# Will this change to a Trainium2 kernel pass its check?

The kernel runs 3 model parts in a row (gte, moonl, ernie) on the 8 cores of one Trainium2 chip. It is written with Tile and Bass and kept as a source tree under src/, which a build step joins into one file. The check builds it, runs it in the instruction-level simulator with the race detector on, and compares the outputs with a reference. The source before the change passes.

## The change

~~~diff
--- a/src/schedule.py
+++ b/src/schedule.py
@@ -29,13 +29,12 @@
 from src.moonl import rows as m_rows
 def loads(k):
     s, gate = k.s, stream.gate
-    values = e_loads.values(k)
-    items = g_loads.own(k) + g_loads.up_w(k) + g_loads.down_w(k) + m_loads.queries(k)
-    items += [gate(s.s_mix, 2 * SENT)] + m_loads.latent(k)
-    items += [gate(s.s_x1, 3 * SENT)] + m_loads.out_w(k) + m_loads.gate_up_w(k)
-    items += [gate(s.s_part, 3 * SENT), gate(s.dn, 4)] + e_loads.keys(k)
-    items += [gate(s.s_lat, 4 * SENT)] + m_loads.down_w(k) + e_loads.small(k) + e_loads.gate_w(k)
-    items += [gate(s.s_mmix, SENT)] + values
+    items = g_loads.own(k) + g_loads.up_w(k) + g_loads.down_w(k) + m_loads.queries(k) + m_loads.latent(k)
+    items += [gate(s.s_mix, 2 * SENT)] + m_loads.out_w(k)
+    items += [gate(s.s_x1, 3 * SENT)] + m_loads.gate_up_w(k) + m_loads.down_w(k)
+    items += [gate(s.s_part, 3 * SENT), gate(s.dn, 4)] + e_loads.keys(k) + e_loads.gate_w(k)
+    items += [gate(s.s_lat, 4 * SENT)] + e_loads.small(k)
+    items += [gate(s.vp, 4)] + e_loads.values(k)
     items += [gate(s.s_h2, 3 * SENT)] + e_loads.queries(k)
     items += [gate(s.kev_a, 8), gate(s.kev_d, 9)] + e_loads.out_w(k)
     items += [gate(s.s_mpart, 3 * SENT), gate(s.s_y, SENT)] + e_loads.up_w(k)
~~~

## Review

The change reorders the load stream in src/schedule.py: gates move, s_mmix is dropped and vp is introduced as a gate. What do the first 80 lines of src/schedule.py show of the load order and of its surroundings?

~~~text
$ cat -n src/schedule.py | sed -n '1,80p'
1	from types import SimpleNamespace
2	from src.common import arena, attention, consts, params, sems, stream
3	from src.common import exchange, warm
4	from src.common.exchange import FIRST_GOT, SENT
5	from src.ernie import attn as e_attn
6	from src.ernie import keys as e_keys
7	from src.ernie import loads as e_loads
8	from src.ernie import mlp as e_mlp
9	from src.ernie import oproj as e_oproj
10	from src.ernie import plan as e_plan
11	from src.ernie import qkv as e_qkv
12	from src.gte import attn as g_attn
13	from src.gte import loads as g_loads
14	from src.gte import mlp as g_mlp
15	from src.gte import oproj as g_oproj
16	from src.gte import plan as g_plan
17	from src.gte import qkv as g_qkv
18	from src.gte import rows as g_rows
19	from src.gte import turn as g_turn
20	from src.moonl import attn as m_attn
21	from src.moonl import inp as m_inp
22	from src.moonl import lift as m_lift
23	from src.moonl import loads as m_loads
24	from src.moonl import mlp as m_mlp
25	from src.moonl import oproj as m_oproj
26	from src.moonl import plan as m_plan
27	from src.moonl import proj as m_proj
28	from src.moonl import reorder as m_reorder
29	from src.moonl import rows as m_rows
30	def loads(k):
31	    s, gate = k.s, stream.gate
32	    values = e_loads.values(k)
33	    items = g_loads.own(k) + g_loads.up_w(k) + g_loads.down_w(k) + m_loads.queries(k)
34	    items += [gate(s.s_mix, 2 * SENT)] + m_loads.latent(k)
35	    items += [gate(s.s_x1, 3 * SENT)] + m_loads.out_w(k) + m_loads.gate_up_w(k)
36	    items += [gate(s.s_part, 3 * SENT), gate(s.dn, 4)] + e_loads.keys(k)
37	    items += [gate(s.s_lat, 4 * SENT)] + m_loads.down_w(k) + e_loads.small(k) + e_loads.gate_w(k)
38	    items += [gate(s.s_mmix, SENT)] + values
39	    items += [gate(s.s_h2, 3 * SENT)] + e_loads.queries(k)
40	    items += [gate(s.kev_a, 8), gate(s.kev_d, 9)] + e_loads.out_w(k)
41	    items += [gate(s.s_mpart, 3 * SENT), gate(s.s_y, SENT)] + e_loads.up_w(k)
42	    return items
43	def sp(k):
44	    nc, s = k.nc, k.s
45	    first = g_loads.inputs(k) + g_loads.out_w(k) + g_loads.gate_w(k)
46	    stream.issue(k, first, window=sems.RING)
47	    k.pid = nc.sync.partition_id()
48	    rest = loads(k)
49	    k.at = stream.places(first + rest)
50	    stream.issue(k, rest, len(first))
51	    for arrived, n, done in ((s.l0, 2, s.done0), (s.l1, 4, s.done1)):
52	        nc.sync.wait_ge(s.rw, n)
53	        nc.sync.wait_ge(arrived, FIRST_GOT)
54	        nc.sync.nop().then_inc(done, 1)
55	def pool(k):
56	    nc, s = k.nc, k.s
57	    consts.pool(k)
58	    g_qkv.pool_fill(k)
59	    g_qkv.pool(k, k.g.wkh, k.g.wk, "wk")
60	    g_turn.pool(k)
61	    g_qkv.pool(k, k.g.wqh, k.g.wq, "wq")
62	    exchange.hello(k)
63	    consts.pool_loads(k)
64	    attention.pool(k, k.ga)
65	    g_attn.pool(k)
66	    g_oproj.pool(k)
67	    m_reorder.pool(k)
68	    g_mlp.pool(k)
69	    m_inp.pool(k)
70	    m_proj.pool(k)
71	    m_lift.pool(k)
72	    g_rows.pool(k)
73	    attention.pool(k, k.ma)
74	    e_mlp.clear(k)
75	    m_attn.pool(k)
76	    m_oproj.pool(k)
77	    m_mlp.pool(k)
78	    m_rows.pool(k)
79	    e_oproj.pool(k)
80	    e_mlp.pool(k)
~~~

What do lines 81 to 160 of src/schedule.py show of the order in which the stages run on each engine?

~~~text
$ cat -n src/schedule.py | sed -n '81,160p'
81	    for sem, sends in ((s.s_mpart, 3), (s.s_y, 1), (s.sent, 7)):
82	        nc.gpsimd.wait_ge(sem, sends * SENT)
83	def pe(k):
84	    k.pid_pe = k.nc.tensor.partition_id()
85	    k.nc.tensor.wait_ge(k.s.ones, 1)
86	    warm.keep(k, 6, 7)
87	    g_turn.pe(k, (0, 1, 2))
88	    g_turn.pe_biases(k)
89	    g_qkv.pe(k, 0)
90	    g_turn.pe(k, (3, 4))
91	    g_turn.pe_tables(k)
92	    g_qkv.pe(k, 1)
93	    g_qkv.pe(k, 2)
94	    g_qkv.pe_values(k)
95	    g_attn.pe(k, k.ga)
96	    g_turn.pe_own(k)
97	    params.pe(k)
98	    g_oproj.pe(k)
99	    g_mlp.pe(k)
100	    m_inp.pe(k)
101	    m_proj.pe(k)
102	    g_rows.pe(k)
103	    e_keys.pe(k)
104	    m_lift.pe(k)
105	    m_attn.pe(k, k.ma)
106	    m_oproj.pe(k)
107	    m_mlp.pe(k)
108	    m_rows.pe(k)
109	    e_qkv.pe(k)
110	    e_attn.pe(k)
111	    e_oproj.pe(k)
112	    e_mlp.pe(k)
113	    e_mlp.finish_pe(k)
114	def act(k):
115	    consts.act_loads(k)
116	    k.nc.scalar.preload_act_table_set("natural_log_exp_and_others")
117	    g_turn.act(k)
118	    g_qkv.act(k)
119	    attention.act(k, k.ga)
120	    g_turn.act_own(k)
121	    g_oproj.act(k)
122	    g_mlp.act(k)
123	    m_inp.act(k)
124	    m_proj.act(k)
125	    e_keys.act(k)
126	    m_lift.act(k)
127	    attention.act(k, k.ma)
128	    m_oproj.act(k)
129	    m_mlp.act(k)
130	    m_rows.act(k)
131	    e_qkv.act(k)
132	    e_attn.act(k)
133	    e_oproj.act(k)
134	    e_mlp.act(k)
135	    e_mlp.finish_act(k)
136	def dve(k):
137	    k.pid_dve = k.nc.vector.partition_id()
138	    g_turn.dve(k)
139	    g_qkv.dve(k)
140	    attention.dve(k, k.ga)
141	    params.dve(k)
142	    g_oproj.dve(k)
143	    g_mlp.dve(k)
144	    m_inp.dve(k)
145	    m_proj.dve(k)
146	    g_rows.dve(k)
147	    e_keys.dve(k)
148	    m_lift.dve(k)
149	    attention.dve(k, k.ma)
150	    m_oproj.dve(k)
151	    m_mlp.dve(k)
152	    m_rows.dve(k)
153	    e_qkv.dve(k)
154	    m_rows.dve_land(k)
155	    e_attn.dve(k)
156	    e_oproj.dve(k)
157	    e_mlp.dve(k)
158	    e_mlp.finish_dve(k)
159	def run(tc, ins, outs):
160	    nc = tc.nc
~~~

The lines of src/schedule.py so far did not show the ernie memory plan. At which offsets does src/ernie/plan.py place the tiles that the ernie loads fill?

~~~text
$ cat -n src/ernie/plan.py | sed -n '1,21p'
1	from src.common.arena import END, KB, W0, W1, W2, W3, stack
2	from src.common.isa import BF, F32, P
3	from src.moonl import plan as moonl
4	LATER = moonl.KEEP["latA"][0]
5	KEEP = {**stack(LATER, LATER + 2 * KB, ("h2R", (24, 1024), BF)), **stack(LATER + 2 * KB, LATER + 5 * KB, ("parts", (P, 8, 192), BF)), **stack(LATER + 5 * KB, LATER + 6 * KB, ("x2A", (P, 8, 24), F32))}
6	KEYS = stack(W0, W1, ("kc", (P, 6, 11, 128), BF), ("ewg", (P, 8, 384), BF))
7	CACHE = stack(W3, W3 + 34 * KB, ("kT", (P, 66, 128), BF), ("vc", (P, 6, 11, 128), BF))
8	PROJ = stack(W3 + 34 * KB, END, ("ewq", (P, 8, 1024), BF))
9	SMALL = stack(W2 + 22 * KB + 512, W3, ("ewk", (P, 8, 128), BF), ("ewv", (P, 8, 128), BF), ("ewd", (P, 3, 1024), BF))
10	OUT = stack(W0, W0 + 17 * KB, ("ewo", (P, 8, 1024), BF))
11	MLP = stack(W2, W3, ("ewu", (P, 8, 384), BF))
12	PARTNER = stack(moonl.BASE, moonl.ACT["x2"][0], ("x6", (P, 2, 8, 3), BF), ("xoR", (P, 8, 3), F32))
13	ACTS = stack(
14	    moonl.ACT["x2"][0], moonl.ACT["mact"][0],
15	    ("esq", (P, 2, 8, 3), BF), ("exg", (P, 2, 8, 3), F32), ("ers", (P, 6), F32), ("eh6", (P, 2, 8, 3), BF), ("qk", (P, 10, 6), F32), ("et", (P, 9, 6), F32), ("eq6", (P, 9, 6), BF),
16	    ("m1", (P, 48), F32), ("m2", (P, 48), F32), ("m3", (48, 1), F32), ("dg", (48, 48), BF), ("pT", (P, 11, 48), BF), ("pn", (P, 48), F32), ("pvn", (P, 48), F32), ("tot", (P, 48), F32),
17	    ("emix", (P, 48), BF), ("xoS", (P, 8, 3), F32), ("ex2", (P, 8, 3), F32), ("esq2", (P, 8, 3), BF), ("exg2", (P, 8, 3), F32), ("ers2", (P, 3), F32), ("eh2", (P, 8, 3), BF), ("h2A", (P, 8, 24), BF),
18	    ("eact", (P, 72), F32), ("ehid", (P, 3, 24), BF), ("epart", (P, 192), BF), ("yT", (P, 8, 24), BF),
19	)
20	ROWS = {**stack(moonl.ACT["mhid"][0], moonl.ACT["mpart"][0], ("erows", (24, 1024), BF)), **stack(moonl.ACT["mact"][0] + 2 * KB, moonl.ACT["mhid"][0], ("hrow", (3, 1024), BF))}
21	PLAN = {**KEEP, **KEYS, **CACHE, **PROJ, **SMALL, **OUT, **MLP, **PARTNER, **ACTS, **ROWS}
~~~

The lines of src/schedule.py so far did not show the moonl memory plan. At which offsets does src/moonl/plan.py place the tiles that the moonl loads fill?

~~~text
$ cat -n src/moonl/plan.py | sed -n '1,23p'
1	from src.common.arena import ACTS, ACTS_END, END, KB, LAND, LAND_END, W1, W2, W3, stack
2	from src.common.isa import BF, F32, P
3	KEEP = stack(LAND + 16 * KB, LAND_END, ("land1", (64, 8, 1024), BF), ("latA", (P, 8, 2, 64), BF), ("krA", (96, 8, 64), BF), ("qA", (96, 8, 128), BF))
4	MLP = {**stack(W1, W2, ("mwd", (P, 6, 1024), BF)), **stack(W2, W3, ("mwg", (P, 8, 704), BF), ("mwu", (P, 8, 704), BF))}
5	OUT = stack(W3 + 34 * KB, END, ("mwo", (P, 8, 1024), BF))
6	IN = stack(W3, W3 + 34 * KB, ("wq9", (P, 9, 12, 128), BF), ("wkv", (P, 8, 288), BF), ("lift", (P, 2, 2, 128), BF), ("tab", (64, 2, 16), BF), ("tab8", (64, 2, 8, 16), BF))
7	BASE = ACTS + 1920 + 960 + 1536
8	ATT = stack(
9	    BASE, ACTS_END,
10	    ("msq", (P, 6, 64), BF), ("mxg", (P, 8, 64), F32), ("mrs", (P, 64), F32), ("h", (P, 8, 64), BF), ("csT", (P, 2, 64), BF), ("qn", (P, 8, 64), BF), ("qr", (P, 2, 2, 64), BF),
11	    ("mt", (P, 4, 2, 64), F32), ("kt", (64, 4, 16), F32), ("ss", (64, 1), F32), ("junk", (64, 256), BF), ("lat", (64, 256), BF), ("kr", (64, 32), BF), ("latT", (P, 2, 64), BF),
12	    ("krT", (96, 64), BF), ("latP", (P, 2, 512), BF), ("mq", (P, 2, 512), BF), ("mk", (P, 2, 512), BF), ("mv", (P, 4, 2, 65), BF), ("mpT", (P, 2, 4, 512), BF),
13	    ("mdiag", (P, 8, 128), BF), ("mmx", (P, 8), F32), ("mrc", (P, 2, 4), F32), ("mix", (P, 4, 128), BF),
14	)
15	ACT = stack(
16	    BASE, ACTS_END,
17	    ("mixR", (64, 8, 128), BF), ("x2", (P, 8, 64), F32), ("xg2", (P, 8, 64), F32), ("rs2", (P, 64), F32), ("h2", (P, 4, 8, 64), BF),
18	    ("mact", (P, 2, 512), F32), ("mhid", (P, 6, 256), BF), ("mpart", (P, 3, 512), BF), ("mrecv", (P, 3, 512), BF), ("y1T", (P, 8, 64), BF),
19	)
20	LATE = {**stack(ACT["xg2"][0], ACT["rs2"][0], ("mu", (P, 512), F32)), **stack(ACT["mact"][0], ACT["mhid"][0], ("mrows", (64, 1024), BF)),
21	        **stack(ACT["mpart"][0], ACT["mrecv"][0], ("sq2", (P, 8, 64), BF)), **stack(ACT["mrecv"][0], ACT["y1T"][0], ("mixT", (P, 8, 64), BF))}
22	ACT_END = ACT["y1T"][0] + 1024
23	PLAN = {**KEEP, **MLP, **OUT, **IN, **ATT, **ACT, **LATE}
~~~

The plans place vc at bytes 16896 to 33792 above W3, over wq9, wkv, lift, tab and tab8. Two hazards are open: the vp count and the lost s_mmix. Who touches vp, s_mmix, dn, s_x1, s_mix, s_lat and s_part?

~~~text
$ grep -rnE '\b(vp|s_mmix|dn|s_x1|s_mix|s_lat|s_part)\b' src
src/gte/mlp.py:37:    dve.wait_ge(s.dn, 4)
src/gte/mlp.py:44:        exchange.to_die(k, [(x, g.psum[:, x - 1], g.part[:, x - 1], arrived)], s.s_part)
src/gte/attn.py:47:        exchange.to_all(k, k.g.recv[24 * part : 24 + 16 * part], k.g.mix[64 * part : 64 * part + 64, 0:x], k.s.xa, k.s.s_mix, "rearrange",
src/gte/qkv.py:42:        last.then_inc(s.vp, 1)
src/gte/qkv.py:53:        act.wait_ge(s.vp, i + 1)
src/gte/oproj.py:54:    exchange.to_die(k, [(x, g.x1T[:, x], g.x1T[:, 0], s.xx1) for x in range(1, 4)], s.s_x1)
src/moonl/proj.py:67:    for sem, sends in ((s.s_mix, 2), (s.s_x1, 3), (s.s_part, 3)):
src/moonl/proj.py:70:    exchange.to_all(k, m.krA[64:96], m.krT[64:96, :], s.xk, s.s_lat, "repeat", "R p f -> S p R f")
src/moonl/proj.py:72:    exchange.to_all(k, m.latA[:].rearrange("p r t n -> p r (t n)"), m.latT[:].rearrange("p t n -> p (t n)"), s.xl, s.s_lat, "repeat", "R p f -> S p R f")
src/moonl/proj.py:74:    exchange.to_all(k, m.qA[0:64], m.qn[:], s.xn, s.s_lat, "rearrange", "R (h d) S n -> S d R (h n)", h=2)
src/moonl/proj.py:76:    exchange.to_all(k, m.qA[64:96], m.qr[:].rearrange("p x h n -> p x (h n)"), s.xr, s.s_lat, "rearrange", "R (S d) x c -> S (x d) R c", d=16)
src/moonl/mlp.py:29:    dve.wait_ge(s.dn, 8)
src/moonl/attn.py:46:    k.nc.gpsimd.wait_ge(k.s.s_lat, 4 * SENT)
src/moonl/attn.py:48:    exchange.to_all(k, m.mixR[:], m.mix[:], k.s.xm, k.s.s_mmix, "rearrange", "R (S i) b n -> S (b i) R n", i=16)
src/moonl/lift.py:20:    last.then_inc(s.vp, 1)
src/moonl/lift.py:37:    dve.wait_ge(s.vp, 4)
src/schedule.py:34:    items += [gate(s.s_mix, 2 * SENT)] + m_loads.latent(k)
src/schedule.py:35:    items += [gate(s.s_x1, 3 * SENT)] + m_loads.out_w(k) + m_loads.gate_up_w(k)
src/schedule.py:36:    items += [gate(s.s_part, 3 * SENT), gate(s.dn, 4)] + e_loads.keys(k)
src/schedule.py:37:    items += [gate(s.s_lat, 4 * SENT)] + m_loads.down_w(k) + e_loads.small(k) + e_loads.gate_w(k)
src/schedule.py:38:    items += [gate(s.s_mmix, SENT)] + values
src/common/mlp.py:44:    last.then_inc(s.dn, 1)
src/common/mlp.py:48:        act.wait_ge(s.dn, d0 + x)
src/common/sems.py:5:    "qk", "raw", "rp", "vp", "vv",
src/common/sems.py:8:    "mtd", "op", "gt", "up", "ga", "hd", "dn", "pt", "su",
src/common/sems.py:13:    "s_mix", "s_x1", "s_part", "s_lat", "s_mmix", "s_h2", "s_mpart", "s_y",
~~~

The grep showed vp incremented at src/gte/qkv.py line 42 and src/moonl/lift.py line 20, and src/moonl/lift.py line 37 waiting for 4. Does a count of 4 mean that every PE read of m.lift has ended?

~~~text
$ cat -n src/moonl/lift.py | sed -n '1,48p'
1	from src.common.exchange import GOT
2	from src.common.stream import landed
3	def blocks(ap):
4	    return ap.rearrange("p (b r i) -> p b r i", b=4, r=8)
5	def from_cores(ap):
6	    return ap.rearrange("p r (b i) -> p b r i", b=4)
7	def pe(k):
8	    pe, m, s = k.nc.tensor, k.m, k.s
9	    landed(k, pe, "mlift")
10	    pe.wait_ge(s.lp, 2)
11	    for h in range(2):
12	        for t in range(2):
13	            last = pe.matmul(k.bank.f32(h, 512, rows=(0, 64)), m.lift[:, t, h, 0:64], m.latP[:, t, :], start=t == 0, stop=t == 1)
14	        last.then_inc(s.kn, 1)
15	    pe.wait_ge(s.qx, 1)
16	    for b in range(4):
17	        for t in range(2):
18	            last = pe.matmul(k.bank.f32(2, 512)[:, 128 * b : 128 * b + 128].rearrange("p (h e) -> p h e", h=2), m.latP[:, t, b * 128 : b * 128 + 128],
19	                             m.lift[:, t, :, 64:128], start=t == 0, stop=t == 1)
20	    last.then_inc(s.vp, 1)
21	def act(k):
22	    act, m, s = k.nc.scalar, k.m, k.s
23	    for h in range(2):
24	        act.wait_ge(s.kn, h + 1)
25	        act.copy(m.mk[0:64, h, :], k.bank.f32(h, 512, rows=(0, 64))).then_inc(s.ke, 1)
26	    act.wait_ge(s.xn, GOT)
27	    act.wait_ge(s.xr, GOT)
28	    act.copy(blocks(m.mq[0:96, 1]), from_cores(m.qA[:, :, 64:128])).then_inc(s.qo_a, 1)
29	def dve(k):
30	    dve, m, s = k.nc.vector, k.m, k.s
31	    dve.wait_ge(s.xl, GOT)
32	    for t in range(2):
33	        dve.tensor_copy(blocks(m.latP[:, t]), from_cores(m.latA[:, :, t])).then_inc(s.lp, 1)
34	    dve.wait_ge(s.xn, GOT)
35	    dve.wait_ge(s.xr, GOT)
36	    dve.tensor_copy(blocks(m.mq[0:96, 0]), from_cores(m.qA[:, :, 0:64])).then_inc(s.qo_d, 1)
37	    dve.wait_ge(s.vp, 4)
38	    dve.tensor_copy(m.mv[:, :, :, 0:64], k.bank.f32(2, 512).rearrange("p (b h e) -> p b h e", b=4, h=2)).then_inc(s.vv, 1)
39	def pool(k):
40	    pool, m, s = k.nc.gpsimd, k.m, k.s
41	    pool.memset(m.mv[:, :, :, 64:65], 1.0).then_inc(s.ones, 1)
42	    pool.wait_ge(s.ones, 3)
43	    for t in (m.mq, m.mk):
44	        pool.memset(t[96:128], 0.0).then_inc(s.ones, 1)
45	    pool.wait_ge(s.ones, 5)
46	    pool.wait_ge(s.xk, GOT)
47	    for h in range(2):
48	        pool.tensor_copy(blocks(m.mk[64:96, h]), from_cores(m.krA[64:96])).then_inc(s.ko, 1)
~~~

The grep showed vp incremented at src/gte/qkv.py line 42 with waits for i + 1 at line 53. How many increments does g_qkv.pe_values give vp?

~~~text
$ cat -n src/gte/qkv.py | sed -n '28,90p'
28	            last = pe.matmul(block_bank(k, b, part), w[:, t, part, :], g.xT[:, t, cols], start=t == 0, stop=t == 5)
29	        last.then_inc(s.qk, 1)
30	def pe_values(k):
31	    pe, g, s = k.nc.tensor, k.g, k.s
32	    landed(k, pe, "wv")
33	    landed(k, pe, "bv")
34	    pe.wait_ge(s.tab, 2)
35	    for i, (_, tiles) in enumerate(VBANKS):
36	        if i == 2:
37	            pe.wait_ge(s.raw, 1)
38	        for j, tile in enumerate(tiles):
39	            pe.matmul(v_bank(k, i)[:, j], k.c.ones[0:1, :], g.bv[:], start=True, stop=False)
40	            for t in range(6):
41	                last = pe.matmul(v_bank(k, i)[:, j], g.xT[:, t, tile * 128 : tile * 128 + 128], g.wv[:, t, :], start=False, stop=t == 5)
42	        last.then_inc(s.vp, 1)
43	def act(k):
44	    act, g, s = k.nc.scalar, k.g, k.s
45	    act.wait_ge(s.par, 1)
46	    for b in range(3):
47	        for part in range(2):
48	            act.wait_ge(s.qk, 2 * b + part + 1)
49	            j = 2 * part + (b < 2)
50	            act.activation(g.raw[:, b, part, :], block_bank(k, b, part), ACT.Identity, bias=k.c.qkb[:, j : j + 1]).then_inc(s.raw, 1)
51	    act.wait_ge(s.ones, 2)
52	    for i, (_, tiles) in enumerate(VBANKS):
53	        act.wait_ge(s.vp, i + 1)
54	        act.copy(g.v[:, tiles[0] : tiles[-1] + 1, :, 0:64], v_bank(k, i).rearrange("p t (h d) -> p t h d", h=3)).then_inc(s.vv, 1)
55	def rotate(k, b, out, cols):
56	    dve, g, s = k.nc.vector, k.g, k.s
57	    both = lambda ap: spread(ap, 1, 2)
58	    dve.wait_ge(s.rp, 4 * b)
59	    dve.wait_ge(s.raw, 2 * b + 2)
60	    x = g.raw[:, b]
61	    dve.tensor_tensor(g.t[:, 1][0:64], x[64:128], both(g.sinT[64:128, cols]), op=ALU.mult).then_inc(s.rp, 1)
62	    dve.tensor_tensor(g.t[:, 1][64:128], x[0:64], both(g.sinT[0:64, cols]), op=ALU.mult).then_inc(s.rp, 1)
63	    dve.tensor_tensor(g.t[:, 0], x, both(g.cosT[:, cols]), op=ALU.mult).then_inc(s.rp, 1)
64	    dve.wait_ge(s.rp, 4 * b + 3)
65	    dve.tensor_tensor(out, g.t[:, 0], g.t[:, 1], op=ALU.add).then_inc(s.rp, 1)
66	def dve(k):
67	    dve, g, s = k.nc.vector, k.g, k.s
68	    dve.wait_ge(s.tab, 2)
69	    for b in range(2):
70	        cols = slice(320 * b, 320 * b + 320)
71	        rotate(k, b, g.kk[:, :, cols], cols)
72	    rotate(k, 2, g.q[:], bass.ds(k.pid_dve % 2 * 320, 320))
73	    dve.wait_ge(s.rp, 12)
74	    for j, (out, cols) in enumerate(((slice(0, 320), slice(0, 320)), (slice(320, 384), slice(256, 320)), (slice(384, 640), slice(0, 256)))):
75	        dve.tensor_scalar(g.qm[:, out], g.q[:, 0, cols], k.c.pick[:, min(j, 1) : min(j, 1) + 1], None, op0=ALU.mult).then_inc(s.rp, 1)
76	def pool(k, dst, src, name):
77	    pool, s = k.nc.gpsimd, k.s
78	    rows = dst[:].rearrange("p t b (x h d) -> p t b x h d", x=2, h=2)
79	    cols = src[:].rearrange("p t (h x d) -> p t h x d", h=3, x=2)
80	    landed(k, pool, name)
81	    for x in range(2):
82	        pool.tensor_copy(rows[:, :, 0, x], cols[:, :, 0:2, x]).then_inc(s.wh, 1)
83	        pool.tensor_copy(rows[:, :, 1, x, 0], cols[:, :, 2, x]).then_inc(s.wh, 1)
84	def pool_fill(k):
85	    g = k.g
86	    for w in (g.wkh, g.wqh):
87	        k.nc.gpsimd.memset(w[:].rearrange("p t b (x h d) -> p t b x h d", x=2, h=2)[:, :, 1, :, 1], 0.0)
88	    k.nc.gpsimd.memset(g.diag[:, 7, :], 0.0)
89	    k.nc.gpsimd.memset(g.pT[:, :, :, 320:384], 1.0)
90	    k.nc.gpsimd.memset(g.v[:, :, :, 64:65], 1.0).then_inc(k.s.ones, 1)
~~~

The grep showed waits for s_mix, s_x1 and s_part at line 67 of src/moonl/proj.py. In what order do they and the reads of wq9, wkv and tab run, and which of them stand ahead of vp?

~~~text
$ cat -n src/moonl/proj.py | sed -n '1,76p'
1	from src.common import exchange
2	from src.common.consts import col
3	from src.common.exchange import SENT
4	from src.common.isa import ACT, ALU, cast, spread
5	from src.common.rope import rotate
6	from src.common.stream import landed
7	def pe(k):
8	    pe, m, s = k.nc.tensor, k.m, k.s
9	    landed(k, pe, "mwkv")
10	    pe.wait_ge(s.no, 4)
11	    for bank, cols in ((1, slice(0, 256)), (4, slice(256, 288))):
12	        ps = k.bank.f32(bank, cols.stop - cols.start, rows=(0, 64))
13	        for t in range(8):
14	            last = pe.matmul(ps, m.h[:, t, :], m.wkv[:, t, cols], start=t == 0, stop=t == 7)
15	        last.then_inc(s.lt, 1)
16	    pe.wait_ge(s.ro, 24)
17	    pr = k.bank.f32(3, 256).rearrange("p (j n) -> p j n", j=4)
18	    pn = k.bank.f32(2, 512).rearrange("p (j n) -> p j n", j=8)
19	    def tile(out, j):
20	        for t in range(8):
21	            last = pe.matmul(out, m.wq9[:, t, j, :], m.h[:, t, :], start=t == 0, stop=t == 7)
22	        return last
23	    for j in range(4):
24	        last = tile(pr[:, j, :], 8 + j)
25	    last.then_inc(s.qk, 1)
26	    for j in range(2):
27	        tile(pn[:, j, :], j)
28	    pe.wait_ge(s.rk, 6)
29	    pe.wait_ge(s.mtc, 1)
30	    pe.transpose(k.bank.bf(5, 64, rows=(64, 96)), m.kr[:], k.c.id[:64, :64]).then_inc(s.ltt, 1)
31	    pe.wait_ge(s.la, 4)
32	    for t in range(2):
33	        last = pe.transpose(k.bank.bf(6, 128)[:, 64 * t : 64 * t + 64], m.lat[:, t * 128 : t * 128 + 128], k.c.id[:64, :64])
34	    last.then_inc(s.ltt, 1)
35	    for j in range(2, 8):
36	        last = tile(pn[:, j, :], j)
37	    last.then_inc(s.qk, 1)
38	def act(k):
39	    act, m, s = k.nc.scalar, k.m, k.s
40	    act.wait_ge(s.lt, 1)
41	    act.activation(m.junk[:], k.bank.f32(1, 256, rows=(0, 64)), ACT.Square, accum_out=m.ss[:]).then_inc(s.la, 1)
42	    act.wait_ge(s.la, 1)
43	    act.activation(m.ss[:], m.ss[:], ACT.Ln, bias=k.c.eps[0:64, 1:2], scale=1.0 / 256).then_inc(s.la, 1)
44	    act.wait_ge(s.la, 2)
45	    act.activation(m.ss[:], m.ss[:], ACT.Exp, scale=-0.5).then_inc(s.la, 1)
46	    act.wait_ge(s.ltt, 1)
47	    act.copy(m.krT[64:96, :], k.bank.bf(5, 64, rows=(64, 96))).then_inc(s.lx, 1)
48	    act.wait_ge(s.qk, 8)
49	    act.copy(m.qn[:].rearrange("p j n -> p (j n)"), k.bank.f32(2, 512)).then_inc(s.qx, 1)
50	def dve(k):
51	    dve, m, s = k.nc.vector, k.m, k.s
52	    dve.wait_ge(s.lt, 2)
53	    pk = k.bank.f32(4, 32, rows=(0, 64))
54	    rotate(dve, s.rk, 0, (m.kr[:, 0:16], m.kr[:, 16:32]), pk[:, 0:16], pk[:, 16:32], m.tab[:, 0, :], m.tab[:, 1, :], [m.kt[:, j] for j in range(4)])
55	    dve.wait_ge(s.la, 3)
56	    dve.tensor_scalar(m.lat[:], k.bank.f32(1, 256, rows=(0, 64)), m.ss[:], None, op0=ALU.mult).then_inc(s.la, 1)
57	    dve.wait_ge(s.ltt, 2)
58	    pl = k.bank.bf(6, 128).rearrange("p (t n) -> p t n", t=2)
59	    dve.tensor_tensor(m.latT[:], pl, cast(col(k, "moonl_g_c"), 64), op=ALU.mult).then_inc(s.lz, 1)
60	    dve.wait_ge(s.qk, 7)
61	    dve.wait_ge(s.mtc, 1)
62	    halves = k.bank.f32(3, 256).rearrange("p (h x n) -> p h x n", h=2, x=2)
63	    cos, sin = (spread(m.csT[:, j], 1, 2) for j in range(2))
64	    rotate(dve, s.rq, 0, (m.qr[:, 0], m.qr[:, 1]), halves[:, :, 0], halves[:, :, 1], cos, sin, [m.mt[:, j] for j in range(4)])
65	def pool(k):
66	    pool, m, s = k.nc.gpsimd, k.m, k.s
67	    for sem, sends in ((s.s_mix, 2), (s.s_x1, 3), (s.s_part, 3)):
68	        pool.wait_ge(sem, sends * SENT)
69	    pool.wait_ge(s.lx, 1)
70	    exchange.to_all(k, m.krA[64:96], m.krT[64:96, :], s.xk, s.s_lat, "repeat", "R p f -> S p R f")
71	    pool.wait_ge(s.lz, 1)
72	    exchange.to_all(k, m.latA[:].rearrange("p r t n -> p r (t n)"), m.latT[:].rearrange("p t n -> p (t n)"), s.xl, s.s_lat, "repeat", "R p f -> S p R f")
73	    pool.wait_ge(s.qx, 1)
74	    exchange.to_all(k, m.qA[0:64], m.qn[:], s.xn, s.s_lat, "rearrange", "R (h d) S n -> S d R (h n)", h=2)
75	    pool.wait_ge(s.rq, 6)
76	    exchange.to_all(k, m.qA[64:96], m.qr[:].rearrange("p x h n -> p x (h n)"), s.xr, s.s_lat, "rearrange", "R (S d) x c -> S (x d) R c", d=16)
~~~

The moonl plan places tab and tab8 above W3. In what order do the Pool read of m.tab, the tab8 reads and their waits run in src/moonl/inp.py?

~~~text
$ cat -n src/moonl/inp.py | sed -n '1,34p'
1	from src.common import warm
2	from src.common.consts import col
3	from src.common.isa import ALU, cast, spread
4	from src.common.norms import rms_act, rms_dve, rms_pe
5	from src.common.stream import landed
6	TILES = [0, 1, 2, 3, 4, 5, 0, 1]
7	def x(k, first, last):
8	    return k.g.y0T[:, TILES[first] : TILES[last] + 1, 0:64]
9	def act(k):
10	    m = k.m
11	    k.nc.scalar.wait_ge(k.s.no, 3)
12	    rms_act(k, 2, 0, x(k, 0, 5), m.msq[:], m.mrs[:], k.bank.f32(0, 64), 8, k.c.eps[:, 1:2])
13	def pe(k):
14	    pe, m, s = k.nc.tensor, k.m, k.s
15	    pe.wait_ge(s.mt8, 1)
16	    pt = k.bank.bf(5, 128)
17	    for j in range(2):
18	        last = pe.transpose(pt[:, 64 * j : 64 * j + 64], m.tab8[:, j].rearrange("p r d -> p (r d)"), k.c.id[:64, :64])
19	    last.then_inc(s.mtp, 1)
20	    rms_pe(k, 2, 0, m.msq[:], k.bank.f32(0, 64), TILES)
21	    warm.keep(k, 5, 7)
22	def dve(k):
23	    dve, m, s = k.nc.vector, k.m, k.s
24	    gain = col(k, "moonl_g_a")
25	    dve.wait_ge(s.no, 3)
26	    dve.tensor_tensor(m.mxg[:, 0:6], x(k, 0, 5), cast(gain[:, 0:6], 64), op=ALU.mult)
27	    dve.tensor_tensor(m.mxg[:, 6:8], x(k, 6, 7), cast(gain[:, 6:8], 64), op=ALU.mult).then_inc(s.ng, 1)
28	    dve.wait_ge(s.mtp, 1)
29	    dve.tensor_copy(m.csT[:].rearrange("p j n -> p (j n)"), k.bank.bf(5, 128)).then_inc(s.mtc, 1)
30	    rms_dve(k, 2, 0, m.mxg[:], m.mrs[:], m.h[:])
31	def pool(k):
32	    pool, m, s = k.nc.gpsimd, k.m, k.s
33	    landed(k, pool, "mtab")
34	    pool.tensor_copy(m.tab8[:], spread(m.tab[:], 2, 8)).then_inc(s.mt8, 1)
~~~

Lines 7 to 20 of src/moonl/lift.py put the vp increment after every PE read of m.lift there. Open: s_mmix has lost its waiter. How does to_all in exchange.py use the send semaphore?

~~~text
$ cat -n src/common/exchange.py | sed -n '1,36p'
1	from concourse.replica_groups import PhysicalAddress, get_dma_mask_from_physical, get_hbm_peer, logical_to_physical_core_id
2	ARMS = 128
3	SENT = 16
4	FIRST_BITS = {1: 16, 2: 16, 3: 16, 4: 8, 5: 8, 6: 8, 7: 8}
5	FIRST_GOT = sum(FIRST_BITS.values())
6	GOT = 16
7	def to_all(k, dst, src, arrived, sent, kind, pattern, **sizes):
8	    k.nc.gpsimd.remote_dma_broadcast_einops(dst, src, remote_sem=arrived, local_sem=sent, sizes=sizes or None, **{kind: pattern})
9	def hello(k):
10	    k.nc.gpsimd.wait_ge(k.s.ones, 2)
11	    to_all(k, k.c.hello[:], k.c.zero[0:16, 0:16], k.s.hi, k.s.sent, "repeat", "R p f -> S p R f")
12	def to_partner(k, dst, src, arrived, sent):
13	    for arm in k.nc.gpsimd.switch_core_id(n=ARMS):
14	        peer = get_hbm_peer(arm.pa)
15	        k.nc.gpsimd.remote_dma(dst, src, remote_sem=arrived, local_sem=sent, pid=peer.peer_pid, routing_id=peer.peer_routing_id,
16	                               dma_engine_mask=peer.peer_dma_mask)
17	def to_die(k, moves, sent):
18	    for arm in k.nc.gpsimd.switch_core_id(n=ARMS):
19	        for x, dst, src, arrived in moves:
20	            peer = PhysicalAddress.from_phys(logical_to_physical_core_id(arm.logical ^ x))
21	            mask = get_dma_mask_from_physical(arm.pa.phys, peer.phys)
22	            assert mask == 0xFFFF, (arm.logical, x, mask)
23	            k.nc.gpsimd.remote_dma(dst, src, remote_sem=arrived, local_sem=sent, pid=peer.pnc, routing_id=peer.rid, dma_engine_mask=mask)
24	def route_to_first(arm):
25	    first = PhysicalAddress.from_phys(logical_to_physical_core_id(arm.logical - arm.logical % 8))
26	    return first, get_dma_mask_from_physical(arm.pa.phys, first.phys)
27	def to_first(k, slots, src, arrived):
28	    for arm in k.nc.gpsimd.switch_core_id(n=ARMS):
29	        r = arm.logical % 8
30	        if r:
31	            first, mask = route_to_first(arm)
32	            assert mask.bit_count() == FIRST_BITS[r], (arm.logical, mask)
33	            k.nc.gpsimd.remote_dma(slots[r], src, remote_sem=arrived, local_sem=k.s.sent, pid=first.pnc, routing_id=first.rid, dma_engine_mask=mask)
34	            k.nc.gpsimd.sem_inc(arrived, FIRST_GOT)
35	        if r == 0 or FIRST_BITS[r] < SENT:
36	            k.nc.gpsimd.sem_inc(k.s.sent, SENT - FIRST_BITS.get(r, 0))
~~~

The plan lines leave m.mix at 27200 to 28224 above BASE, beyond y1T. Do other lines clear semaphores or touch m.mix, and what does VBANKS count?

~~~text
$ grep -rnE 'alloc_sbuf|ACT_END|ACTS_END|VBANKS|sem_clear|clear\(|\.mix\b|W[0-3]\b|\.place\(|def (keep|rotate)|\.h2\b.*s_h2|s\.rk\b|s\.s_h2' src
src/gte/attn.py:35:        return g.mix[:, :, 64 * h : 64 * h + 64], bank_v(h)[:, :, 0:64], bank_v(h)[:, :, 64], g.rc[:, h % 2, :]
src/gte/attn.py:47:        exchange.to_all(k, k.g.recv[24 * part : 24 + 16 * part], k.g.mix[64 * part : 64 * part + 64, 0:x], k.s.xa, k.s.s_mix, "rearrange",
src/gte/plan.py:1:from src.common.arena import ACTS, ACTS_END, KB, LAND, W0, W1, W2, W3, stack
src/gte/plan.py:4:MLP = stack(W0, W1, ("wg", (P, 6, 768), BF), ("wu", (P, 6, 768), BF), ("wd", (P, 6, 768), BF))
src/gte/plan.py:5:WO = stack(W1, W2, ("woA", (P, 4, 768), BF), ("woB", (P, 2, 768), BF))
src/gte/plan.py:7:    W2, W3,
src/gte/plan.py:12:    ACTS, ACTS_END,
src/gte/plan.py:16:OWN = stack(ACTS_END - 3 * KB, ACTS_END, ("xo", (80, 768), BF), ("xoT", (P, 6, 80), BF))
src/gte/plan.py:18:    ACTS + 1920, ACTS_END - 3 * KB,
src/gte/qkv.py:5:VBANKS = ((2, (0, 1)), (3, (2, 3)), (4, (4,)))
src/gte/qkv.py:9:    bank, tiles = VBANKS[i]
src/gte/qkv.py:35:    for i, (_, tiles) in enumerate(VBANKS):
src/gte/qkv.py:52:    for i, (_, tiles) in enumerate(VBANKS):
src/gte/qkv.py:55:def rotate(k, b, out, cols):
src/ernie/mlp.py:37:def clear(k):
src/ernie/plan.py:1:from src.common.arena import END, KB, W0, W1, W2, W3, stack
src/ernie/plan.py:6:KEYS = stack(W0, W1, ("kc", (P, 6, 11, 128), BF), ("ewg", (P, 8, 384), BF))
src/ernie/plan.py:7:CACHE = stack(W3, W3 + 34 * KB, ("kT", (P, 66, 128), BF), ("vc", (P, 6, 11, 128), BF))
src/ernie/plan.py:8:PROJ = stack(W3 + 34 * KB, END, ("ewq", (P, 8, 1024), BF))
src/ernie/plan.py:9:SMALL = stack(W2 + 22 * KB + 512, W3, ("ewk", (P, 8, 128), BF), ("ewv", (P, 8, 128), BF), ("ewd", (P, 3, 1024), BF))
src/ernie/plan.py:10:OUT = stack(W0, W0 + 17 * KB, ("ewo", (P, 8, 1024), BF))
src/ernie/plan.py:11:MLP = stack(W2, W3, ("ewu", (P, 8, 384), BF))
src/moonl/proj.py:28:    pe.wait_ge(s.rk, 6)
src/moonl/proj.py:54:    rotate(dve, s.rk, 0, (m.kr[:, 0:16], m.kr[:, 16:32]), pk[:, 0:16], pk[:, 16:32], m.tab[:, 0, :], m.tab[:, 1, :], [m.kt[:, j] for j in range(4)])
src/moonl/attn.py:32:        return m.mix[:, :, 64 * h : 64 * h + 64], bank_v(h)[:, :, 0:64], bank_v(h)[:, :, 64], m.mrc[:, h]
src/moonl/attn.py:48:    exchange.to_all(k, m.mixR[:], m.mix[:], k.s.xm, k.s.s_mmix, "rearrange", "R (S i) b n -> S (b i) R n", i=16)
src/moonl/plan.py:1:from src.common.arena import ACTS, ACTS_END, END, KB, LAND, LAND_END, W1, W2, W3, stack
src/moonl/plan.py:4:MLP = {**stack(W1, W2, ("mwd", (P, 6, 1024), BF)), **stack(W2, W3, ("mwg", (P, 8, 704), BF), ("mwu", (P, 8, 704), BF))}
src/moonl/plan.py:5:OUT = stack(W3 + 34 * KB, END, ("mwo", (P, 8, 1024), BF))
src/moonl/plan.py:6:IN = stack(W3, W3 + 34 * KB, ("wq9", (P, 9, 12, 128), BF), ("wkv", (P, 8, 288), BF), ("lift", (P, 2, 2, 128), BF), ("tab", (64, 2, 16), BF), ("tab8", (64, 2, 8, 16), BF))
src/moonl/plan.py:9:    BASE, ACTS_END,
src/moonl/plan.py:16:    BASE, ACTS_END,
src/moonl/plan.py:22:ACT_END = ACT["y1T"][0] + 1024
src/moonl/oproj.py:45:    exchange.to_die(k, [(x, k.m.h2[:, x], k.m.h2[:, 0], k.s.xx2) for x in range(1, 4)], k.s.s_h2)
src/schedule.py:39:    items += [gate(s.s_h2, 3 * SENT)] + e_loads.queries(k)
src/schedule.py:74:    e_mlp.clear(k)
src/schedule.py:162:    k.c, k.g, k.m, k.e = (arena.place(nc, p) for p in (consts.PLAN, g_plan.PLAN, m_plan.PLAN, e_plan.PLAN))
src/common/warm.py:2:def keep(k, n, bank):
src/common/arena.py:6:ACTS, ACTS_END = 58 * KB, 97 * KB
src/common/arena.py:7:W0, W1, W2, W3, END = 97 * KB, 125 * KB, 137 * KB, 171 * KB, 223 * KB + 512
(42 lines in all)
~~~

VBANKS has three entries, so gte gives vp three and lift one. The exchange lines showed s_mmix as the local_sem of one broadcast, and the change removes its one waiter. What do the last lines of src/schedule.py do at the end of the run, where an unfinished send or an unwaited semaphore could matter?

~~~text
$ cat -n src/schedule.py | sed -n '159,176p'
159	def run(tc, ins, outs):
160	    nc = tc.nc
161	    k = SimpleNamespace(tc=tc, nc=nc, ins=ins, outs=outs, s=sems.make(tc), bank=arena.Banks(nc), tables=consts.tables(nc))
162	    k.c, k.g, k.m, k.e = (arena.place(nc, p) for p in (consts.PLAN, g_plan.PLAN, m_plan.PLAN, e_plan.PLAN))
163	    s = k.s
164	    k.ga, k.ma = g_attn.describe(k), m_attn.describe(k)
165	    placed = [t[:] for part in (k.c, k.g, k.m, k.e) for t in vars(part).values()] + [k.bank.all[:]]
166	    rows = {s.done0: k.g.land0[:], s.done1: k.m.land1[:]}
167	    done = {(sem, 1): [t] for sem, t in rows.items()} | {(s.done2, 2): [t for t in placed if all(t.tensor.name != r.tensor.name for r in rows.values())]}
168	    with tc.tile_critical(name="layers", done=done):
169	        for program in (sp, pool, pe, act, dve):
170	            program(k)
171	    out = outs[0][:, :].rearrange("(j r) d -> j r d", r=8)
172	    with tc.If(k.pid == 0):
173	        nc.sync.dma_start(out[16:80], k.g.land0[0:64])
174	        nc.sync.dma_start(out[0:16], k.g.land0[64:80])
175	        nc.sync.dma_start(outs[1][:, :].rearrange("(i r) d -> i r d", r=8), k.m.land1[:])
176	    nc.scalar.dma_start(outs[2][:, :], k.e.erows[:])
~~~

The end-of-kernel handling stays open. The lines read close the memory hazards named below. Does the run accept a broadcast whose local semaphore has lost its waiter?

## Verdict

1. The change loads latent, the moonl down_w and the ernie gate_w earlier, and gates values on vp 4 instead of s_mmix.
2. vc covers part of wq9, then wkv, lift, tab and part of tab8. gte gives vp three increments (src/gte/qkv.py 5, 42), lift the fourth (src/moonl/lift.py 20), after its PE reads of m.lift. PE has by then read wq9 and wkv and waited for mt8, ro 24 and rk 6 (src/moonl/inp.py 15, src/moonl/proj.py 16, 28). This hazard is closed.
3. The ernie keys still precede s_lat and vp in the stream, and latent precedes the keys. No cycle appears in the lines read.
4. m.mix lies at 27200 to 28224 above BASE; the moonl ACT stack ends at 24832, and the ernie tiles there lie lower. No overwrite was found.
5. The grep showed schedule.py line 38 as the only wait for s_mmix. The send at src/moonl/attn.py 48 still increments it, now without a wait. src/schedule.py 81 waits only for s_mpart, s_y and sent. A semaphore clear at kernel end, likely but unread, would not be ordered after that increment. This weighs most and is open; a semaphore race is likely.

Forecast: semaphore race.

## The check

~~~text
tile_stack_gte_moonl_ernie.py: 43 modules, 1728 lines
E   concourse.bass_interp.WorkerRaceCondition: Worker process crashed during simulation: 1 (exit code 1), 2 (exit code 1), 3 (exit code 1), 4 (exit code 1), 5 (exit code 1), 6 (exit code 1), 7 (exit code 1), 8 (exit code 1)
E   Worker 1 raised bass_rust.SemaphoreRace: Pool (I-8267) clears semaphore 219:s_mmix from 16 to 0 but is not ordered after these increments of it, which may then land after it:
E     Pool (I-2369) (incremented it to 16)
E   (The other workers' errors are in this exception's `raised`, and on stderr.)
1 failed
~~~

## Finding the cause

The run answered the open question: Pool I-8267 clears semaphore s_mmix from 16 to 0, not ordered after the increment by I-2369. Do the workers in check.log name s_mmix alone, or other semaphores or tiles too, whose waits must also return?

~~~text
$ grep -rnE 'SemaphoreRace|RaceCondition|clears semaphore|incremented it|onflicting|uninitialized|Deadlock' check.log
29:bass_rust.SemaphoreRace: Pool (I-8267) clears semaphore 219:s_mmix from 16 to 0 but is not ordered after these increments of it, which may then land after it:
44:bass_rust.SemaphoreRace: Pool (I-8267) clears semaphore 219:s_mmix from 16 to 0 but is not ordered after these increments of it, which may then land after it:
59:bass_rust.SemaphoreRace: Pool (I-8267) clears semaphore 219:s_mmix from 16 to 0 but is not ordered after these increments of it, which may then land after it:
74:bass_rust.SemaphoreRace: Pool (I-8267) clears semaphore 219:s_mmix from 16 to 0 but is not ordered after these increments of it, which may then land after it:
89:bass_rust.SemaphoreRace: Pool (I-8267) clears semaphore 219:s_mmix from 16 to 0 but is not ordered after these increments of it, which may then land after it:
104:bass_rust.SemaphoreRace: Pool (I-8267) clears semaphore 219:s_mmix from 16 to 0 but is not ordered after these increments of it, which may then land after it:
119:bass_rust.SemaphoreRace: Pool (I-8267) clears semaphore 219:s_mmix from 16 to 0 but is not ordered after these increments of it, which may then land after it:
134:bass_rust.SemaphoreRace: Pool (I-8267) clears semaphore 219:s_mmix from 16 to 0 but is not ordered after these increments of it, which may then land after it:
149:E   concourse.bass_interp.WorkerRaceCondition: Worker process crashed during simulation: 1 (exit code 1), 2 (exit code 1), 3 (exit code 1), 4 (exit code 1), 5 (exit code 1), 6 (exit code 1), 7 (exit code 1), 8 (exit code 1)
150:E   Worker 1 raised bass_rust.SemaphoreRace: Pool (I-8267) clears semaphore 219:s_mmix from 16 to 0 but is not ordered after these increments of it, which may then land after it:
151:E     Pool (I-2369) (incremented it to 16)
~~~

The eight SemaphoreRace lines of the tracebacks that the grep prints from check.log name s_mmix alone, cleared from 16 to 0 by Pool I-8267 without being ordered after its increments; the summary, at line 151, names I-2369 as the increment. No other semaphore or tile is named. Does a wait for s_mmix in the closing loop of pool in src/schedule.py cure it, with the reordered loads kept?

The message names Pool I-8267, which clears s_mmix from 16 to 0, and Pool I-2369, whose send raises it to 16. I-2369 is likely the broadcast of m.mix at src/moonl/attn.py line 48, where s_mmix is the local semaphore. Before the change, the only wait for it in src/ was gate(s.s_mmix, SENT) on nc.sync, ahead of values, at line 38 of src/schedule.py. The change replaced that line with gate(s.vp, 4), which guards the memory of vc but says nothing of the send. The message names Pool for both the increment and the clear and still finds them unordered, so Pool's own order did not place the increment before the clear. The closing loop of pool at line 81 waits for s_mpart, s_y and sent, but not for s_mmix.

~~~diff
--- a/src/schedule.py
+++ b/src/schedule.py
@@ -77,7 +77,7 @@
     m_rows.pool(k)
     e_oproj.pool(k)
     e_mlp.pool(k)
-    for sem, sends in ((s.s_mpart, 3), (s.s_y, 1), (s.sent, 7)):
+    for sem, sends in ((s.s_mmix, 1), (s.s_mpart, 3), (s.s_y, 1), (s.sent, 7)):
         nc.gpsimd.wait_ge(sem, sends * SENT)
 def pe(k):
     k.pid_pe = k.nc.tensor.partition_id()
~~~

The check will likely pass: Pool then waits for s_mmix to reach 16 before its clear, and the value loads still start at vp 4. A further race that the first error hid is possible, but the memory and counts read so far show none.

~~~text
tile_stack_gte_moonl_ernie.py: 43 modules, 1728 lines
Relative error of output 0 in the simulator: 3.685e-03
Relative error of output 1 in the simulator: 6.470e-03
Relative error of output 2 in the simulator: 8.131e-03
1 passed
~~~

## Why

The change replaced gate(s.s_mmix, SENT) ahead of the value loads in src/schedule.py with gate(s.vp, 4), and with it went the one wait for s_mmix in src/. The broadcast of m.mix at line 48 of src/moonl/attn.py still names s_mmix as its local semaphore. The check raised SemaphoreRace: Pool's clear of s_mmix from 16 to 0 was not ordered after the increment that had brought it to 16. Adding (s.s_mmix, 1) to the closing loop of pool in src/schedule.py was the sole edit, and the check passed with every reordered load and the vp gate kept.

In these three versions the clear of s_mmix held with a wait for its 16 in place, in the load stream before the value loads or on Pool at the end, and failed with neither.

Read before the verdict: src/schedule.py:1-80, src/schedule.py:81-160, src/ernie/plan.py:1-21, src/moonl/plan.py:1-23, src/moonl/lift.py:1-48, src/gte/qkv.py:28-90, src/moonl/proj.py:1-76, src/moonl/inp.py:1-34, src/common/exchange.py:1-36, src/schedule.py:159-176.
